# Will this change to a Trainium2 kernel pass its check?

The kernel runs 4 model parts in a row (deberta, fastc, griffin, zamba) on the 8 cores of one Trainium2 chip. It is written with Tile and Bass and kept as a source tree under src/, which a build step joins into one file. The check builds it, runs it in the instruction-level simulator with the race detector on, and compares the outputs with a reference. The source before the change passes.

## The change

~~~diff
--- a/src/common/stream.py
+++ b/src/common/stream.py
@@ -10,7 +10,7 @@
         nc, sem, slot, count = self.k.nc, self.sem[i % SLOTS], self.slots[i % SLOTS], before
         for kind, at, pitch, src in parts:
             if kind == "b":
-                pieces = [(slot[16 * r : 16 * r + 16, at : at + src.shape[2]], src[r]) for r in range(8)]
+                pieces = [(slot[:, at : at + src.shape[2]], src)]
             else:
                 src = src.rearrange("c p n -> p c n") if kind == "a" else src.rearrange("(c p) n -> p c n", p=128)
                 start = at // pitch * pitch
--- a/src/deberta/attention.py
+++ b/src/deberta/attention.py
@@ -10,7 +10,11 @@
             counts.append(heads.scale(k, counts[-1], 0, H, 0, k["mix"], T))
         if h == 10:
             counts.append(heads.turn_back(k, counts[-1], H, 0, k["mix"], k["mixT"], k["rev"], bias, T))
-    heads.attend(k, 0, H, k["keys"], k["values"], k["qT"], pair("p"), pair("pt"), pair("s"), lambda h: k[f"pos{h // 3}"][0:T, h % 3, :], T, between)
+    def pos(h):
+        if h % 3 == 0:
+            k.nc.vector.wait_ge(k.got[4 + h // 3], 48)
+        return k[f"pos{h // 3}"][0:T, h % 3, :]
+    heads.attend(k, 0, H, k["keys"], k["values"], k["qT"], pair("p"), pair("pt"), pair("s"), pos, T, between)
     for i, (lo, w) in enumerate(HALVES):
         begin_rows(k, k.bank(i)[0:T, 0:w], k["x16"][0:T, lo : lo + w], k["row_bo"][:, lo : lo + w], k["ident"])
     n = heads.scale(k, counts[-1], 0, H, 1, k["mix"], T)
--- a/src/deberta/config.py
+++ b/src/deberta/config.py
@@ -8,6 +8,6 @@
 FF = 3072
 EPS = 1e-5
 FIRST = 0
-WK, WV, WQ, WO, UP, DOWN = 0, 1, 2, 3, 4, 8
+WK, WQ, WV, WO, UP, DOWN = 0, 1, 2, 3, 4, 8
 HALVES = ((0, 512), (512, 256))
 
--- a/src/deberta/load.py
+++ b/src/deberta/load.py
@@ -15,12 +15,10 @@
     for name, src in ROWS:
         nc.scalar.dma_start(out=k[name][:], in_=k.ins["deberta_" + src].rearrange("(o f) -> o f", o=1)).then_inc(k.got[3], 16)
     done[(k.got[3], 16 * len(ROWS))] = [k[name][:] for name, _ in ROWS]
-def load_bias(k, done):
+def load_bias(k, j):
     nc, flat = k.nc, k.ins["deberta_pos_bias"]
-    for j in range(4):
-        for row, n, first in windows(k.pid_sp):
-            at = flat[3 * j : 3 * j + 3, bass.ds(768 - n - first, 768)]
-            src = bass.AP(tensor=at.tensor, offset=at.offset, ap=[[1, n], [1535, 3], [1, 768]])
-            nc.sync.dma_start(out=k[f"pos{j}"][T - row - n : T - row, :, :], in_=src).then_inc(k.got[4 + j], 16)
-        done[(k.got[4 + j], 48)] = [k[f"pos{j}"][:]]
+    for row, n, first in windows(k.pid_sp):
+        at = flat[3 * j : 3 * j + 3, bass.ds(768 - n - first, 768)]
+        src = bass.AP(tensor=at.tensor, offset=at.offset, ap=[[1, n], [1535, 3], [1, 768]])
+        nc.sync.dma_start(out=k[f"pos{j}"][T - row - n : T - row, :, :], in_=src).then_inc(k.got[4 + j], 16)
 
--- a/src/deberta/plan.py
+++ b/src/deberta/plan.py
@@ -30,7 +30,7 @@
 MAIN = "x16 qT s0 s1 p0 p1 pt0 pt1 mix mixT norm x1T wide_gm wide_bm row_gm row_bm row_bo row_bdown hidT keys values pos0 pos1 pos2 pos3 y0"
 def loads(ins):
     w = lambda n: ins["deberta_w_" + n]
-    out = [[("", 0, D, w(n)[:, :])] for n in ("k", "v", "q", "o")]
+    out = [[("", 0, D, w(n)[:, :])] for n in ("k", "q", "v", "o")]
     out += [[("", 0, D, w("up")[:, D * j : D * j + D])] for j in range(4)]
     out += [[("", 0, D, w("down")[D * j : D * j + D, :])] for j in range(4)]
     return out
--- a/src/deberta/qkv.py
+++ b/src/deberta/qkv.py
@@ -29,7 +29,7 @@
         mm.then_inc(k.pe, 1)
         out.append(ps)
     return out
-def keys_values(k, n, ws, done):
+def keys(k, n, ws, done):
     p, a, v, g = n
     nc = k.nc
     nc.tensor.wait_ge(k.dve, v - 1)
@@ -40,18 +40,21 @@
         bias = k["cols0"][:, m].unsqueeze(2).to_broadcast([128, 3, OWN])
         nc.vector.wait_ge(k.pe, p + half + 1)
         nc.vector.tensor_tensor(out=k["keys_own"][:, m, :], in0=ps, in1=bias, op=ALU.add).then_inc(k.dve, 1)
+    done[(k.dve, v + 2)] = [k["keys_own"][:]]
+    return p + 2, a, v + 2, g
+def values(k, n, ws, done):
+    p, a, v, g = n
+    nc, w = k.nc, ws.view(FIRST + WV, C, D)
     nc.tensor.wait_ge(ws.sem[WV], 16)
-    w = ws.view(FIRST + WV, C, D)
     for i, (lo, width) in enumerate(((0, 512), (512, 256))):
         ps = k.bank(2 + i)[0:OWN, 0:width]
         for c in range(C):
             mm = nc.tensor.matmul(ps, lhsT=k["xT"][:, c, EDGE : EDGE + OWN], rhs=w[:, c, lo : lo + width], start=c == 0, stop=c == C - 1)
         mm.then_inc(k.pe, 1)
-        nc.scalar.wait_ge(k.pe, p + 3 + i)
+        nc.scalar.wait_ge(k.pe, p + 1 + i)
         nc.scalar.copy(out=k["values_own"][0:OWN, lo : lo + width], in_=ps).then_inc(k.act, 1)
-    done[(k.dve, v + 2)] = [k["keys_own"][:]]
     done[(k.act, a + 2)] = [k["values_own"][:]]
-    return p + 4, a + 2, v + 2, g
+    return p + 2, a + 2, v, g
 def queries(k, n, ws):
     p, a, v, g = n
     nc, b8 = k.nc, k["stat"][:, 56:62]
--- a/src/schedule.py
+++ b/src/schedule.py
@@ -52,21 +52,25 @@
 def deberta(k, ws):
     nc, loads = k.nc, d_plan.loads(k.ins)
     with section(k, "d_keys") as done:
-        for i in range(3):
-            ws.load(i, loads[i], done)
+        ws.load(0, loads[0], done)
+        ws.load(1, loads[1], done)
         k.pid_act, k.pid_sp = nc.scalar.partition_id(), nc.sync.partition_id()
         d_load.load_rows(k, done)
-        d_load.load_bias(k, done)
+        d_load.load_bias(k, 0)
+        ws.load(2, loads[2], done)
         n = build_consts(k)
         n = d_qkv.turn_x(k, n)
-        n = d_qkv.keys_values(k, n, ws, done)
+        n = d_qkv.keys(k, n, ws, done)
         n = d_qkv.queries(k, n, ws)
+        n = d_qkv.values(k, n, ws, done)
         f_load.load_small(k, done)
         close(k, done, n, "ident twice rev ones ones32 half cols0 stat x16 xT qT vrows vrows2 w0 w1 w2 banks0 banks1 banks2 banks3")
     gather(k, k["keys"][:], k["keys_own"][:].rearrange("p m t -> p (m t)"), "R p f -> S p R f")
     gather(k, k["values"][:], k["values_own"][0:96, :], "R (c i) f -> S (R i) c f", c=6)
     with section(k, "d_main") as done:
         nc.sync.wait_ge(k.scored, 1)
+        for j in range(1, 4):
+            d_load.load_bias(k, j)
         for i in range(3, 12):
             ws.load(i, loads[i], done)
         load_rows(k, k["vrows2"], g_load.rows(k) + z_load.rows(k), k.got[3])
@@ -142,7 +146,9 @@
         n = z_fold.fold_in(k, n, ws, (*z_fold.PG, *z_fold.U[0:2]))
         close(k, done, n, "g_h g_upa g_upb g_diaga g_diagb g_sidea g_sideb cols2 g_c half w6 w7 w8 banks0 banks1 banks2")
     gather(k, k["g_ub"][:], k["g_ucb"][0:32, :], "R (b i) t -> S (R i) b t", b=2)
-    gather(k, k["g_ua"][:], k["g_uca"][:], "R p t -> S p R t")
+    receive(k, send(k, k["g_ua"][:], k["g_uca"][:], "R p t -> S p R t"), hold=True)
+    gather(k, k["y1all"][:, :], k["y1"][4:100, :], "R p f -> S (R p) f")
+    k.nc.scalar.dma_start(out=k.outs[1][:, :], in_=k["y1all"][:, :])
     with section(k, "g_recur") as done:
         n = g_gates.gates(k, (0, 0, 0, 0), ws)
         n = g_gates.recur(k, n, done)
~~~

## Review

The diff reorders loads and projections in deberta() of src/schedule.py, splits load_bias per group, and replaces the gather of g_ua by receive with send and hold=True. What do the sections around these hunks contain, and where do y1, y1all and outs[1] stand now?

~~~text
$ cat -n src/schedule.py | sed -n '1,80p'
1	from concourse import bass
2	from src.common import exchange
3	from src.common.arena import BF, Kit
4	from src.common.consts import build_consts, place_consts
5	from src.common.exchange import gather, receive, scatter, send
6	from src.common.section import close, section
7	from src.common.stream import Stream
8	from src.common.vectors import load_rows, turn_rows
9	from src.deberta import attention as d_attention
10	from src.deberta import ffn as d_ffn
11	from src.deberta import load as d_load
12	from src.deberta import plan as d_plan
13	from src.deberta import qkv as d_qkv
14	from src.fastc import attention as f_attention
15	from src.fastc import conv as f_conv
16	from src.fastc import ffn as f_ffn
17	from src.fastc import finish as f_finish
18	from src.fastc import load as f_load
19	from src.fastc import plan as f_plan
20	from src.fastc import qkv as f_qkv
21	from src.fastc.config import F1DOWN, F1UP, F2DOWN, F2UP
22	from src.griffin import gates as g_gates
23	from src.griffin import handover as g_handover
24	from src.griffin import inproj as g_inproj
25	from src.griffin import load as g_load
26	from src.griffin import mlp as g_mlp
27	from src.griffin import outproj as g_outproj
28	from src.griffin import plan as g_plan
29	from src.zamba import fold as z_fold
30	from src.zamba import inproj as z_inproj
31	from src.zamba import load as z_load
32	from src.zamba import outproj as z_outproj
33	from src.zamba import plan as z_plan
34	from src.zamba import ssd as z_ssd
35	LANDING = ("keys", "values", "f_keys", "f_values", "g_h", "g_x1", "g_ua", "g_ub", "g_sa", "g_sb", "g_x2", "g_ss8", "g_hid0", "g_hid1", "g_hid2", "z_x", "z_v0", "z_v1", "z_ss", "y3all")
36	def run(tc, ins, outs, stack):
37	    k = Kit(tc, ins, outs, stack)
38	    place_consts(k)
39	    ws = Stream(k)
40	    d_plan.place(k)
41	    f_plan.place(k)
42	    g_plan.place(k)
43	    z_plan.place(k)
44	    for i in range(3):
45	        k.t[f"y{i}all"] = k.nc.dram_tensor(f"y{i}all", list(outs[i].shape), BF)
46	    stack.enter_context(tc.manual_schedule())
47	    with exchange.open_exchange(k, [k[n] for n in (*LANDING, "y0all", "y1all", "y2all")]):
48	        y0 = deberta(k, ws)
49	        fastc(k, ws, y0)
50	        y2 = griffin(k, ws)
51	        zamba(k, ws, y2)
52	def deberta(k, ws):
53	    nc, loads = k.nc, d_plan.loads(k.ins)
54	    with section(k, "d_keys") as done:
55	        for i in range(3):
56	            ws.load(i, loads[i], done)
57	        k.pid_act, k.pid_sp = nc.scalar.partition_id(), nc.sync.partition_id()
58	        d_load.load_rows(k, done)
59	        d_load.load_bias(k, done)
60	        n = build_consts(k)
61	        n = d_qkv.turn_x(k, n)
62	        n = d_qkv.keys_values(k, n, ws, done)
63	        n = d_qkv.queries(k, n, ws)
64	        f_load.load_small(k, done)
65	        close(k, done, n, "ident twice rev ones ones32 half cols0 stat x16 xT qT vrows vrows2 w0 w1 w2 banks0 banks1 banks2 banks3")
66	    gather(k, k["keys"][:], k["keys_own"][:].rearrange("p m t -> p (m t)"), "R p f -> S p R f")
67	    gather(k, k["values"][:], k["values_own"][0:96, :], "R (c i) f -> S (R i) c f", c=6)
68	    with section(k, "d_main") as done:
69	        nc.sync.wait_ge(k.scored, 1)
70	        for i in range(3, 12):
71	            ws.load(i, loads[i], done)
72	        load_rows(k, k["vrows2"], g_load.rows(k) + z_load.rows(k), k.got[3])
73	        z_load.load_small(k, k.got[3])
74	        done[(k.got[3], 16 * 27)] = [k["vrows2"][:], k["z_wdt"][:], k["z_heads"][:]]
75	        n = d_attention.attend(k, (0, 0, 0, 0))
76	        n = d_ffn.project(k, n, ws)
77	        f_plan.load_behind_deberta(k, ws, done, n)
78	        n = d_ffn.normed(k, n)
79	        n = f_load.turn_small(k, n)
80	        n = d_ffn.ffn(k, n, ws)
~~~

The first 80 lines of src/schedule.py show the old d_keys and d_main order, y1all among the exchange tensors, and a wait on k.scored at line 69 ahead of the loads; y1 and outs[1] stand further on. Following the last hunk in this file: what surrounds the gathers of g_ub and g_ua, and where is y1 gathered in the old source?

~~~text
$ cat -n src/schedule.py | sed -n '81,160p'
81	        close(k, done, n, d_plan.MAIN + " " + f_plan.PREPARED + " ident rev ones half cols0 stat banks0 banks1 banks2 banks3")
82	    return send(k, k["y0all"][:, :], k["y0"][4:100, :], "R p f -> S (R p) f")
83	def fastc(k, ws, y0):
84	    with section(k, "f_first") as done:
85	        nc, loads = k.nc, g_plan.loads(k.ins)
86	        n = f_ffn.first_norm(k, (0, 0, 0, 0))
87	        n = f_ffn.half_step(k, n, 24, ws, "f1", F1UP, F1DOWN, k["y0"])
88	        n = f_load.diagonals(k, n)
89	        for i in range(2):
90	            nc.sync.wait_ge(k.upped, 32 + 8 * i)
91	            ws.load(24 + i, loads[i], done)
92	        nc.sync.wait_ge(k.pe, n[0])
93	        ws.load(26, loads[2], done)
94	        ws.load(27, loads[3], done)
95	        n = f_ffn.normed(k, n, 6, True, "a")
96	        n = f_qkv.qkv(k, n, ws, done)
97	        nc.sync.wait_ge(k.pe, n[0])
98	        ws.load(28, loads[4], done)
99	        n = turn_rows(k, n, k["vrows2"], k["cols2"], 7)
100	        n = g_load.constants(k, n)
101	        close(k, done, n, f_plan.FIRST_PART + " vrows2 cols2 g_c ident twice ones half stat w5 banks0 banks1 banks2 banks3")
102	    receive(k, y0, hold=True)
103	    k.nc.scalar.dma_start(out=k.outs[0][:, :], in_=k["y0all"][:, :])
104	    gather(k, k["f_keys"][:], k["f_keys_own"][:].rearrange("p m t -> p (m t)"), "R p f -> S p R f")
105	    gather(k, k["f_values"][:], k["f_values_own"][0:96, :], "R (c i) f -> S (R i) c f", c=6)
106	    with section(k, "f_main") as done:
107	        k.nc.gpsimd.memset(k["fu2"][:], 0.0).then_inc(k.pool, 1)
108	        n = f_attention.attend(k, (0, 0, 0, 1), ws)
109	        z_loads = z_plan.loads(k)
110	        nc.sync.wait_ge(k.pe, n[0])
111	        ws.load(29, loads[5], done)
112	        n = f_ffn.normed(k, n, 0, False, "c")
113	        n = f_conv.gated(k, n, ws)
114	        nc.sync.wait_ge(k.pe, n[0])
115	        ws.load(30, z_loads[0], done)
116	        n = f_conv.convolve(k, n, ws)
117	        nc.sync.wait_ge(k.pe, n[0])
118	        ws.load(31, z_loads[1], done)
119	        n = f_ffn.normed(k, n, 1, False, "f2")
120	        n = f_ffn.half_step(k, n, 40, ws, "f2", F2UP, F2DOWN, k["fx"])
121	        n = g_load.fold_in(k, n, ws)
122	        n = g_load.diagonals(k, n)
123	        n = g_load.fold_mlp(k, n, ws)
124	        for i in range(2):
125	            nc.sync.wait_ge(k.upped, 48 + 8 * i)
126	            ws.load(32 + i, z_loads[2 + i], done)
127	        nc.sync.wait_ge(k.pe, n[0])
128	        for i in range(2):
129	            ws.load(34 + i, z_loads[4 + i], done)
130	        n = f_finish.finish(k, n)
131	        n = g_handover.prepare(k, n, done)
132	        close(k, done, n, f_plan.MAIN + " g_diaga g_diagb cols2 ident twice ones half stat w0 w3 w4 banks0 banks1 banks2 banks3")
133	    gather(k, k["g_h"][:], k["g_hs"][:], "R p c t -> S p R c t")
134	    scatter(k, k["g_x1"][:], k["g_xs"][:], "R p S t -> S p R t")
135	    gather(k, k["y1all"][:, :], k["y1"][4:100, :], "R p f -> S (R p) f")
136	    k.nc.sync.dma_start(out=k.outs[1][:, :], in_=k["y1all"][:, :])
137	def griffin(k, ws):
138	    with section(k, "g_in") as done:
139	        n = g_inproj.branches(k, (0, 0, 0, 0), ws, done)
140	        k.nc.sync.wait_ge(k.pe, n[0])
141	        ws.load(36, z_plan.loads(k)[6], done)
142	        n = z_fold.fold_in(k, n, ws, (*z_fold.PG, *z_fold.U[0:2]))
143	        close(k, done, n, "g_h g_upa g_upb g_diaga g_diagb g_sidea g_sideb cols2 g_c half w6 w7 w8 banks0 banks1 banks2")
144	    gather(k, k["g_ub"][:], k["g_ucb"][0:32, :], "R (b i) t -> S (R i) b t", b=2)
145	    gather(k, k["g_ua"][:], k["g_uca"][:], "R p t -> S p R t")
146	    with section(k, "g_recur") as done:
147	        n = g_gates.gates(k, (0, 0, 0, 0), ws)
148	        n = g_gates.recur(k, n, done)
149	        n = z_load.constants(k, n)
150	        n = z_fold.fold_in(k, n, ws, (*z_fold.U[2:], *z_fold.Z[0:1]))
151	        names = " ".join(f"g_{x}{t}" for x in ("u", "uc", "keep", "ti", "root", "trail", "side") for t in "ab")
152	        close(k, done, n, names + " w1 g_c z_heads z_headf z_eps z_skip z_tri z_diag ident cols2 w7 w8 w9 w10 banks0 banks1")
153	    gather(k, k["g_sb"][:], k["g_gsb"][0:32, :], "R (b i) t -> S (R i) b t", b=2)
154	    gather(k, k["g_sa"][:], k["g_gsa"][:], "R p t -> S p R t")
155	    with section(k, "g_out") as done:
156	        n = g_outproj.project(k, (0, 0, 0, 0), ws, done)
157	        close(k, done, n, "g_sa g_sb g_x1 g_x2T g_sq g_c cols2 ones ones32 w2 banks3")
158	    gather(k, k["g_x2"][:], k["g_x2b"][:], "R p t -> S p R t")
159	    gather(k, k["g_ss8"][:], k["g_ssrow"][:], "R p t -> S (R p) t")
160	    for m in range(3):
~~~

Lines 135-136 of src/schedule.py already gather y1 into y1all and copy it to outs[1] by nc.sync, and no hunk removes them, so the added lines repeat both. The diff calls receive, send and gather of src/common/exchange.py: which semaphores and waits do these use, and what orders a landing against an earlier reader?

~~~text
$ cat -n src/common/exchange.py | sed -n '1,80p'
1	from contextlib import contextmanager
2	ALL = [list(range(8))]
3	TRANSFERS = 24
4	@contextmanager
5	def open_exchange(k, landing):
6	    with k.tc.collective(replica_groups=ALL, shared_outs=[t[:] for t in landing], sems=TRANSFERS) as cc:
7	        k.cc, k.sent = cc, 0
8	        yield
9	def next_sem(k):
10	    k.sent += 1
11	    return k.cc.sems[k.sent - 1]
12	def send(k, dst, src, pattern, **sizes):
13	    sem = next_sem(k)
14	    return sem, k.cc.remote_dma_broadcast_einops(dst, src, remote_sem=sem, repeat=pattern, sizes=sizes or None), dst
15	def receive(k, ticket, hold=False):
16	    sem, n, dst = ticket
17	    k.cc.wait_inc(sem, n, acquire=[dst], block_collective=hold)
18	def gather(k, dst, src, pattern, **sizes):
19	    receive(k, send(k, dst, src, pattern, **sizes))
20	def scatter(k, dst, src, pattern):
21	    sem = next_sem(k)
22	    n = k.cc.remote_dma_broadcast_einops(dst, src, remote_sem=sem, rearrange=pattern)
23	    k.cc.wait_inc(sem, n, acquire=[dst])
~~~

Lines 3-23 of src/common/exchange.py show that each transfer takes the next of 24 semaphores and that a wait acquires dst. The added gather of y1 takes one more than before. From the end of the last read of src/schedule.py: how many transfers do the remaining lines spend, and does anything later touch y1all or outs[1]?

~~~text
$ cat -n src/schedule.py | sed -n '158,215p'
158	    gather(k, k["g_x2"][:], k["g_x2b"][:], "R p t -> S p R t")
159	    gather(k, k["g_ss8"][:], k["g_ssrow"][:], "R p t -> S (R p) t")
160	    for m in range(3):
161	        with section(k, f"g_hidden{m}") as done:
162	            n = g_mlp.hidden(k, (0, 0, 0, 0), m, ws, done)
163	            more = (" g_ss8 ones32 g_c banks3", "", " z_wdt w9 w10 cols2")[m]
164	            if m == 2:
165	                n = z_fold.fold_in(k, n, ws, (*z_fold.Z[1:], *z_fold.DT))
166	            close(k, done, n, f"g_x2 g_rs g_gate g_gel w3 w4 banks{m}" + more)
167	        gather(k, k[f"g_hid{m}"][:], k[f"g_hid{m}own"][:], "R p t -> S p R t")
168	    with section(k, "g_down") as done:
169	        n = g_mlp.down(k, (0, 0, 0, 0), ws, done)
170	        close(k, done, n, "g_hid0 g_hid1 g_hid2 g_x2T y2T g_c ones32 ident w5 banks2 banks3")
171	    gather(k, k["z_x"][:], k["y2T"][:, 0:256], "R p t -> S p R t")
172	    return send(k, k["y2all"][:, :], k["y2rows"][:], "R p j f -> S (j p) (R f)")
173	def zamba(k, ws, y2):
174	    with section(k, "z_mix") as done:
175	        n = z_inproj.project(k, (0, 0, 0, 0), ws)
176	        n = z_ssd.mix(k, n, done)
177	        names = "z_x z_sq z_rs z_gate z_tmp z_up z_val z_put z_get z_link z_fade z_m z_ssown z_s z_diag z_tri z_skip z_headf z_eps z_wdt ones"
178	        close(k, done, n, names + " w6 w7 w9 banks0 banks1 banks2 banks3")
179	    for i in range(2):
180	        gather(k, k[f"z_v{i}"][:], k[f"z_own{i}"][:], "R p h t -> S p R h t")
181	    gather(k, k["z_ss"][:], k["z_ssown"][:], "R p i -> S p R i")
182	    receive(k, y2)
183	    mine = k["y2all"][0:256, bass.ds((k.pid_act % 4) * 256, 256)].rearrange("(j p) n -> p j n", p=128)
184	    k.nc.scalar.dma_start(out=k["z_res"][:], in_=mine)
185	    k.nc.scalar.dma_start(out=k.outs[2][:, :], in_=k["y2all"][:, :])
186	    with section(k, "z_out") as done:
187	        n = z_fold.fold_out(k, (0, 0, 0, 0), ws)
188	        n = z_outproj.project(k, n, ws)
189	        close(k, done, n, "z_v0 z_v1 z_ss z_s z_res y3 half cols2 w11 w0 banks0 banks1")
190	    gather(k, k["y3all"][:], k["y3"][:], "R p j n -> S p R j n")
191	    out = k.outs[3].rearrange("(j p) (r n) -> p r j n", p=128, n=256)
192	    for j in range(2):
193	        (k.nc.sync, k.nc.scalar)[j].dma_start(out=out[:, :, j, :], in_=k["y3all"][:, :, j, :])
~~~

The read of src/common/exchange.py left open where the source y1 of the repeated gather lies and until when it stays live. Lines 130-135 of src/schedule.py fill and send it before g_in; the added gather runs after g_in. Which lines of src/ name y1, y1all or the plan lists that place and close them?

~~~text
$ grep -rnE '\by1\b|y1all|z_x16|"y[0-3]"|def place|\.place\(|g_uca|g_ucb' src
src/griffin/handover.py:8:    nc, st, y1 = k.nc, k["stat"], k["y1"][0:T, :]
src/griffin/handover.py:16:    nc.scalar.activation(out=k["fnorm"][0:T, :], in_=y1, func=ACT.Square, accum_out=st[0:T, 0:1]).then_inc(k.act, 1)
src/griffin/handover.py:18:    own = turn(y1, 5)
src/griffin/handover.py:24:    nc.vector.tensor_scalar(out=k["fnorm"][0:T, :], in0=y1, scalar1=st[0:T, 2:3], scalar2=None, op0=ALU.mult).then_inc(k.dve, 1)
src/griffin/inproj.py:34:    nc.vector.tensor_copy(out=k["g_uca"][:], in_=k.bank(4)).then_inc(k.dve, 1)
src/griffin/inproj.py:36:    nc.scalar.copy(out=k["g_ucb"][0:B, :], in_=k.bank(5)[0:B, :]).then_inc(k.act, 1)
src/griffin/inproj.py:37:    done[(k.dve, v + 3)] = [k["g_uca"][:]]
src/griffin/inproj.py:38:    done[(k.act, a + 1)] = [k["g_ucb"][:]]
src/griffin/plan.py:3:def place(k):
src/griffin/plan.py:19:    ("g_uca", (128, N), BF),
src/griffin/plan.py:20:    ("g_ucb", (128, N), BF),
src/deberta/plan.py:3:def place(k):
src/deberta/plan.py:6:    k.place_all(LAST, [("stat", (128, 64), F32), ("y0", (128, D), BF), ("vrows", (128, 128), BF), ("vrows1", (128, 128), BF), ("vrows2", (128, 128), BF)])
src/deberta/ffn.py:39:    return norm.finish_rows(k, n, k["y0"][0:T, :], lambda f: k.ps[2][0:T, f], k["s0"][0:T, :], k["wide_gm"][0:T, :], k["wide_bm"][0:T, :], parts)
src/schedule.py:40:    d_plan.place(k)
src/schedule.py:41:    f_plan.place(k)
src/schedule.py:42:    g_plan.place(k)
src/schedule.py:43:    z_plan.place(k)
src/schedule.py:47:    with exchange.open_exchange(k, [k[n] for n in (*LANDING, "y0all", "y1all", "y2all")]):
src/schedule.py:82:    return send(k, k["y0all"][:, :], k["y0"][4:100, :], "R p f -> S (R p) f")
src/schedule.py:87:        n = f_ffn.half_step(k, n, 24, ws, "f1", F1UP, F1DOWN, k["y0"])
src/schedule.py:135:    gather(k, k["y1all"][:, :], k["y1"][4:100, :], "R p f -> S (R p) f")
src/schedule.py:136:    k.nc.sync.dma_start(out=k.outs[1][:, :], in_=k["y1all"][:, :])
src/schedule.py:144:    gather(k, k["g_ub"][:], k["g_ucb"][0:32, :], "R (b i) t -> S (R i) b t", b=2)
src/schedule.py:145:    gather(k, k["g_ua"][:], k["g_uca"][:], "R p t -> S p R t")
src/schedule.py:190:    gather(k, k["y3all"][:], k["y3"][:], "R p j n -> S p R j n")
src/common/arena.py:25:    def place(self, name, shape, dtype, offset):
src/common/arena.py:33:    def place_all(self, start, table):
src/common/arena.py:35:            self.place(name, shape, dtype, start)
src/common/stream.py:6:        self.slots = [k.place(f"w{i}", (128, SLOT // 2), BF, RING + SLOT * i) for i in range(SLOTS)]
src/common/consts.py:3:def place_consts(k):
src/build.py:181:    def place(name):
src/fastc/plan.py:3:def place(k):
src/fastc/plan.py:5:    k.place("f_rows", (128, 2, D), BF, LAST + 5248)
src/fastc/plan.py:32:    ("y1", (128, D), BF),
src/fastc/plan.py:36:MAIN = "fx ftmp fnorm fhT fhid f_qT fu fu2 fsig fmix fmixT wide_g wide_b f_p0 f_p1 f_pt0 f_pt1 y1 f_keys f_values f_diag f_rows edge cols1"
src/fastc/finish.py:7:    return norm.finish_rows(k, n, k["y1"][0:T, :], lambda f: ps[:, f], k["ftmp"][0:T, :], k["wide_g"][0:T, :], k["wide_b"][0:T, :], [slice(0, D)])
src/fastc/ffn.py:19:    x = k["y0"][0:T, 0:D]
src/zamba/plan.py:4:def place(k):
src/zamba/plan.py:8:    k.place("z_diag", (128, TAPS * TILES, 128), BF, GA + 17920)
(43 lines in all)
~~~

The remaining lines of src/schedule.py spend 13 transfers after the g_ua gather; lines 66, 67, 82, 104, 105, 133-135, 144 and 145 spend 10, so 23 become 24, which fits TRANSFERS. The grep puts y1 in src/fastc/plan.py line 32 and in the MAIN list closed at line 132 of src/schedule.py. Where does y1 lie by offset?

~~~text
$ cat -n src/fastc/plan.py | sed -n '1,60p'
1	from src.common.arena import BF, F32, GB, LAST, WORK
2	from src.fastc.config import BLOCKS, C, D, FF, FIRST, OWN, ROWS, T, TAPS
3	def place(k):
4	    k.place_all(LAST + 2560, [("rope", (128, 4, T), F32), ("rot", (128, 128), BF), ("fropein", (128, 2, 32), BF), ("frope4", (128, 2, 4, 32), BF)])
5	    k.place("f_rows", (128, 2, D), BF, LAST + 5248)
6	    k.place_all(GB, [("f_keys", (128, 8, C * OWN), BF), ("f_values", (128, BLOCKS, D), BF), ("f_diag", (128, TAPS * C, 128), BF)])
7	    end = k.place_all(WORK, OWN_TENSORS)
8	    assert end <= LAST, end - WORK
9	OWN_TENSORS = [
10	    ("fx", (128, D), BF),
11	    ("ftmp", (128, D), F32),
12	    ("fnorm", (128, D), BF),
13	    ("fhT", (128, C, T), BF),
14	    ("fhid", (128, FF // 128, T), BF),
15	    ("fraw", (128, 2, C, T), BF),
16	    ("ft1", (128, C, T), F32),
17	    ("ft2", (128, C, T), F32),
18	    ("f_qT", (128, C, T), BF),
19	    ("f_keys_own", (128, C, OWN), BF),
20	    ("f_values_own", (128, D), BF),
21	    ("fu", (128, C, T), BF),
22	    ("fu2", (128, C, T), BF),
23	    ("fsig", (128, C, T), F32),
24	    ("fmix", (128, D), BF),
25	    ("fmixT", (128, C, T), BF),
26	    ("wide_g", (128, D), F32),
27	    ("wide_b", (128, D), F32),
28	    ("f_p0", (128, 768), BF),
29	    ("f_p1", (128, 768), BF),
30	    ("f_pt0", (128, BLOCKS, T), BF),
31	    ("f_pt1", (128, BLOCKS, T), BF),
32	    ("y1", (128, D), BF),
33	]
34	PREPARED = "vrows1 fropein frope4 cols1 rope rot"
35	FIRST_PART = "y0 fx fnorm fhT fhid fraw ft1 ft2 f_qT f_diag f_rows cols1 rope rot"
36	MAIN = "fx ftmp fnorm fhT fhid f_qT fu fu2 fsig fmix fmixT wide_g wide_b f_p0 f_p1 f_pt0 f_pt1 y1 f_keys f_values f_diag f_rows edge cols1"
37	def row(k, name):
38	    i = ROWS.index(name)
39	    at = 32 * (i % 3)
40	    return k["f_rows"][at : at + 1, i // 3, :]
41	def loads(ins):
42	    w = lambda n: ins["fastc_w_" + n]
43	    n = C * D
44	    out = [[("", 0, 1024, w("f1up")[:, 1024 * j : 1024 * j + 1024])] for j in range(2)]
45	    out += [[("", 0, D, w("f1down")[1024 * j : 1024 * j + 1024, :])] for j in range(2)]
46	    out += [[("", 0, D, w("q")[:, :]), ("", n, D, w("k")[:, :])], [("", 0, D, w("v")[:, :]), ("", n, D, w("o")[:, :])]]
47	    out += [[("", 0, 1024, w("pw1")[:, :])], [("", 0, D, w("pw2")[:, :])]]
48	    out += [[("", 0, 1024, w("f2up")[:, 1024 * j : 1024 * j + 1024])] for j in range(2)]
49	    out += [[("", 0, D, w("f2down")[1024 * j : 1024 * j + 1024, :])] for j in range(2)]
50	    return out
51	def load_behind_deberta(k, ws, done, n):
52	    nc, parts = k.nc, loads(k.ins)
53	    for i in range(3):
54	        ws.load(FIRST + i, parts[i], done)
55	    nc.sync.wait_ge(k.pe, n[0])
56	    ws.load(FIRST + 3, parts[3], done, 16)
57	    for j in range(4):
58	        nc.sync.wait_ge(k.upped, 6 * j + 6)
59	        ws.load(FIRST + 4 + j, parts[4 + j], done, 16)
60	    nc.sync.wait_ge(k.pe, n[0] + 5)
~~~

The grep puts g_uca and g_ucb at lines 19-20 of src/griffin/plan.py, whose place function starts at line 3, and z_diag in src/zamba/plan.py. Do griffin tiles lie by offset where src/fastc/plan.py puts y1?

~~~text
$ cat -n src/griffin/plan.py | sed -n '1,75p'
1	from src.common.arena import BF, F32, GA, GB, LAST, WORK
2	from src.griffin.config import A, B, CH, FF, KC, N, PART, TAPS
3	def place(k):
4	    k.place_all(GA, [("g_h", (128, 8, 4, PART), BF), ("g_sa", (128, 8, N), BF), ("g_sb", (128, 2, N), BF), ("g_x1", (128, 8, PART), BF)])
5	    k.place_all(GB, [("g_ua", (128, 8, N), BF), ("g_ub", (128, 2, N), BF)])
6	    k.place_all(GB, [("g_x2", (128, 8, N), BF), ("g_ss8", (8, N), F32), ("g_hid2", (128, 8, N), BF)])
7	    k.place_all(GA, [("g_hid0", (128, 8, N), BF), ("g_hid1", (128, 8, N), BF)])
8	    top = k.place_all(WORK + 34304, [("g_diaga", (128, TAPS, A), BF), ("g_diagb", (128, TAPS, B), BF), ("g_hs", (128, 4, PART), BF), ("g_xs", (128, 8, PART), BF), ("g_c", (128, 16), F32)])
9	    assert top <= LAST, top - WORK
10	    end = k.place_all(WORK, OWN_TENSORS)
11	    assert end <= WORK + 34304, end - WORK
12	    k.place_all(WORK + 2 * 1056 + 4 * 1024, MLP_TENSORS)
13	    k.place_all(LAST - 2048, [("y2T", (128, N), BF), ("y2rows", (128, 4, 128), BF)])
14	OWN_TENSORS = [
15	    ("g_upa", (128, N + 4), BF),
16	    ("g_upb", (128, N + 4), BF),
17	    ("g_sidea", (128, N), BF),
18	    ("g_sideb", (128, N), BF),
19	    ("g_uca", (128, N), BF),
20	    ("g_ucb", (128, N), BF),
21	    ("g_keepa", (128, N), F32),
22	    ("g_keepb", (128, N), F32),
23	    ("g_tia", (128, N), F32),
24	    ("g_tib", (128, N), F32),
25	    ("g_roota", (128, N), F32),
26	    ("g_rootb", (128, N), F32),
27	    ("g_traila", (128, N), BF),
28	    ("g_trailb", (128, N), BF),
29	    ("g_gsa", (128, N), BF),
30	    ("g_gsb", (128, N), BF),
31	    ("g_x2T", (128, N), F32),
32	    ("g_x2b", (128, N), BF),
33	    ("g_sq", (128, N), BF),
34	    ("g_ssrow", (1, N), F32),
35	]
36	MLP_TENSORS = [("g_rs", (128, N), F32), ("g_gate", (128, N), F32), ("g_gel", (128, N), F32), *[(f"g_hid{m}own", (128, N), BF) for m in range(3)]]
37	def channel_rows(at, w, pitch):
38	    by_core = w.rearrange("(r a) n -> r a n", a=CH)
39	    out = [("a", at, pitch, by_core[:, 0:A, :])]
40	    return out + [("b", at + (8 + i) * pitch, pitch, by_core[:, A + 16 * i : A + 16 * i + 16, :]) for i in range(2)]
41	def loads(ins):
42	    w = lambda n: ins["griffin_w_" + n][:, :]
43	    out = [[("", 0, A, w("u")[:, 0:A]), ("", 8 * A, A, w("y")[:, 0:A]), ("", 16 * A, 2 * B, w("u")[:, A:CH]), ("", 16 * A + B, 2 * B, w("y")[:, A:CH])]]
44	    r, i = w("r"), w("i")
45	    at = 2 * KC * A
46	    out += [channel_rows(0, r[:, 0:A], A) + channel_rows(KC * A, i[:, 0:A], A) + channel_rows(at, r[:, A:CH], 2 * B) + channel_rows(at + B, i[:, A:CH], 2 * B)]
47	    out += [channel_rows(0, w("o"), 128)]
48	    out += [[("", 0, FF, w("mgate"))], [("", 0, FF, w("mup"))], [("", 0, 128, w("mdown"))]]
49	    return out
~~~

The plans of fastc and griffin give tile tables by base; what the bases are and how close hands a tile over decide whether y1 is still readable after g_in. Line 132 of src/schedule.py closes y1 before line 135 sends it. What do section and close in src/common/section.py, imported at line 6, do with closed tiles?

~~~text
$ cat -n src/common/section.py | sed -n '1,60p'
1	from contextlib import contextmanager
2	@contextmanager
3	def section(k, name):
4	    done = {}
5	    with k.tc.tile_critical(name=name, done=done):
6	        yield done
7	def close(k, done, n, names):
8	    tensors = [k[name] for name in names.split()]
9	    for sem, count in zip((k.pe, k.act, k.dve, k.pool), n):
10	        if count:
11	            done.setdefault((sem, count), []).extend(t[:] for t in tensors)
~~~

Lines 3-11 of src/common/section.py show that close registers engine counts per tile and leaves offsets alone, so y1 was sent after its close before too. Hazards now open: y1all refilled against readers, PSUM banks of values after queries, counts of the b pieces, pos waits. Which banks and waits does src/deberta/qkv.py, from the diff, use?

~~~text
$ cat -n src/deberta/qkv.py | sed -n '1,80p'
1	from concourse import mybir
2	from src.deberta.config import C, D, EDGE, FIRST, OWN, T, WK, WQ, WV
3	ALU = mybir.AluOpType
4	VECTORS = 54
5	def turn_x(k, n):
6	    p, a, v, g = n
7	    nc = k.nc
8	    ps, cols = k.bank16(7)[:, 0 : C * T], k.bank16(6)[:, 0:VECTORS]
9	    nc.tensor.wait_ge(k.pool, g)
10	    nc.tensor.wait_ge(k.got[0], 48)
11	    for c in range(C):
12	        mm = nc.tensor.transpose(ps[:, c * T : c * T + T], k["x16"][0:T, c * 128 : c * 128 + 128], k["ident"][0:T, 0:T])
13	    mm.then_inc(k.pe, 1)
14	    nc.vector.wait_ge(k.pe, p + 1)
15	    nc.vector.tensor_copy(out=k["xT"][:], in_=ps.rearrange("p (c t) -> p c t", t=T)).then_inc(k.dve, 1)
16	    nc.tensor.wait_ge(k.got[1], 96)
17	    nc.tensor.transpose(cols, k["vrows"][0:VECTORS, :], k["ident"][0:VECTORS, 0:VECTORS]).then_inc(k.pe, 1)
18	    nc.vector.wait_ge(k.pe, p + 2)
19	    nc.vector.tensor_copy(out=k["cols0"][:, 0:VECTORS], in_=cols).then_inc(k.dve, 1)
20	    return p + 2, a, v + 2, g
21	def by_feature(k, w, lo, n, bank):
22	    nc, out = k.nc, []
23	    for half in range(2):
24	        ps = k.bank(bank + half)[:, 0 : 3 * n].rearrange("p (m t) -> p m t", t=n)
25	        for m in range(3):
26	            for c in range(C):
27	                f = (3 * half + m) * 128
28	                mm = nc.tensor.matmul(ps[:, m, :], lhsT=w[:, c, f : f + 128], rhs=k["xT"][:, c, lo : lo + n], start=c == 0, stop=c == C - 1)
29	        mm.then_inc(k.pe, 1)
30	        out.append(ps)
31	    return out
32	def keys_values(k, n, ws, done):
33	    p, a, v, g = n
34	    nc = k.nc
35	    nc.tensor.wait_ge(k.dve, v - 1)
36	    nc.tensor.wait_ge(ws.sem[WK], 16)
37	    nc.vector.wait_ge(k.dve, v)
38	    for half, ps in enumerate(by_feature(k, ws.view(FIRST + WK, C, D), EDGE, OWN, 0)):
39	        m = slice(3 * half, 3 * half + 3)
40	        bias = k["cols0"][:, m].unsqueeze(2).to_broadcast([128, 3, OWN])
41	        nc.vector.wait_ge(k.pe, p + half + 1)
42	        nc.vector.tensor_tensor(out=k["keys_own"][:, m, :], in0=ps, in1=bias, op=ALU.add).then_inc(k.dve, 1)
43	    nc.tensor.wait_ge(ws.sem[WV], 16)
44	    w = ws.view(FIRST + WV, C, D)
45	    for i, (lo, width) in enumerate(((0, 512), (512, 256))):
46	        ps = k.bank(2 + i)[0:OWN, 0:width]
47	        for c in range(C):
48	            mm = nc.tensor.matmul(ps, lhsT=k["xT"][:, c, EDGE : EDGE + OWN], rhs=w[:, c, lo : lo + width], start=c == 0, stop=c == C - 1)
49	        mm.then_inc(k.pe, 1)
50	        nc.scalar.wait_ge(k.pe, p + 3 + i)
51	        nc.scalar.copy(out=k["values_own"][0:OWN, lo : lo + width], in_=ps).then_inc(k.act, 1)
52	    done[(k.dve, v + 2)] = [k["keys_own"][:]]
53	    done[(k.act, a + 2)] = [k["values_own"][:]]
54	    return p + 4, a + 2, v + 2, g
55	def queries(k, n, ws):
56	    p, a, v, g = n
57	    nc, b8 = k.nc, k["stat"][:, 56:62]
58	    nc.vector.tensor_scalar(out=b8, in0=k["cols0"][:, 6:12], scalar1=0.125, scalar2=None, op0=ALU.mult).then_inc(k.dve, 1)
59	    nc.vector.wait_ge(k.dve, v + 1)
60	    nc.tensor.wait_ge(ws.sem[WQ], 16)
61	    for half, ps in enumerate(by_feature(k, ws.view(FIRST + WQ, C, D), 0, T, 4)):
62	        m = slice(3 * half, 3 * half + 3)
63	        nc.vector.wait_ge(k.pe, p + half + 1)
64	        bias = b8[:, m].unsqueeze(2).to_broadcast([128, 3, T])
65	        nc.vector.scalar_tensor_tensor(out=k["qT"][:, m, :], in0=ps[:, :, ::-1], scalar=0.125, in1=bias, op0=ALU.mult, op1=ALU.add).then_inc(k.dve, 1)
66	    return p + 2, a, v + 3, g
~~~

Lines 24, 38, 46 and 61 of src/deberta/qkv.py put keys in banks 0-1, values in 2-3, queries in 4-5, and values waits on p + 1 + i from the p it receives, so the reorder holds. Open: the repeated y1 gather, which follows the g_ua receive with hold=True. Where do lib/concourse lines decide block_collective, acquire and the ordering of landings?

~~~text
$ grep -rnE 'block_collective|def wait_inc|acquire=|shared_outs|def remote_dma_broadcast_einops|def collective\b' lib/concourse
(library or docs, not printed)
~~~

The grep pointed to lib/concourse/open_sends.py line 656, which names block_collective in a message, and to bass.py line 811; it did not show where a landing is ordered against earlier readers. What does the check around line 656 of open_sends.py demand of a second send into a destination such as y1all?

~~~text
$ cat -n lib/concourse/open_sends.py | sed -n '602,681p'
(library or docs, not printed)
~~~

Lines 602-681 of lib/concourse/open_sends.py concern descriptor-ring resets under open sends; they did not show what a second send into y1all must wait for. Still open is whether a peer's landing is ordered behind the local copy of line 136 of src/schedule.py. What do the docs/ pages say about peers, landings and reuse of a destination?

~~~text
$ grep -rnE 'shared_outs|remote_dma.*(race|order|peer|reader|reuse|again|twice)|(peer|other core|remote|landing).*(reuse|again|twice|second|overwrit|still read|race|ready|barrier)|wait_inc' docs
(library or docs, not printed)
~~~

Line 87 of docs/trainium-docs/programming-models/02-tile.md, on the reuse of a pool's bytes, asks that the signal allowing other cores to write a tile name that tile, in its release= (for remote_sem_update synchronizes= serves too) or in the shared_outs of tc.collective; it does not speak of a second write into y1all. Line 47 of src/schedule.py lists y1all in shared_outs at the opening; no release showed before the second y1 gather. b pieces, pos waits and detector coverage stay open. Does the check report the overwrite of y1all?

## Verdict

1. The change splits the d_keys work, defers pos1-pos3, merges the b pieces, and adds a gather of y1 with a second copy to outs[1] after g_ua. It deletes neither line 135 nor line 136 of src/schedule.py, so y1all is filled twice.
2. Transfers rise from 23 to 24, within TRANSFERS (src/common/exchange.py line 3).
3. PSUM: src/deberta/qkv.py uses banks 0-1 for keys, 2-3 for values and 4-5 for queries (lines 24, 38, 46, 61). Values waits from the p it receives, so that reorder holds.
4. Before, each peer wrote y1all once, covered by shared_outs (line 47), and line 136 read it after arrival. Now peers write it again while that nc.sync copy may still read. hold=True on g_ua waits for arrivals on the sending core; exchange.py lines 12-17 show no release from the core that reads. Among the lines read, y1all is listed for peers' writes at the opening alone.
5. The source y1 of the second send is in src/fastc/plan.py line 32; the griffin tables were read, but constants were not, so overlap stays open as a bad read.
6. Still open: the shape and count of the b piece, the engine that reads pos, clearing of got, and whether Tile orders the two outs[1] copies.
7. The heaviest risk is step 4: a peer's second landing likely overlaps the local read of y1all, a data race.

Forecast: data race.

## The check

~~~text
tile_stack_deberta_fastc_griffin_zamba.py: 40 modules, 1799 lines
E   concourse.bass_interp.WorkerRaceCondition: Worker process crashed during simulation: 2 (exit code 1), 3 (exit code 1), 4 (exit code 1), 5 (exit code 1), 6 (exit code 1), 7 (exit code 1), 8 (exit code 1)
E   Worker 2 raised bass_rust.RaceCondition: Multi-core race on y1all: prior op issued by core 1, current op issued by core 0 (detected on core 1)
E   WRITE(y1all) without proper synchronization with prior op READ(y1all) that updates DMAHW1_88 to 16, but this WRITE only waited on DMAHW1_88 >= 0. The prior op is SDMA packets on HWDGE queue of SP (qSPDynamicHW) engines 0,1,2,3,4,5,6,7,8,9,10,11,12,13,14,15 (#94 on engine 0).
E   Prior Instruction I-2246 :  SP DMACopy wait:S[DMAHOSTGEN0_88]>=48 out=[dt.bfloat16@out_1_set:[[24576, 16], [1, 24576]]] in=[dt.bfloat16@y1all_set:[[24576, 16], [1, 24576]]] queue=qSPDynamicHW mode=Copy oob_is_err=True cce_op=AluOpType.bypass single_packet=False ant_dge_precooked=False  update:S[DMAHW1_88]+=16 layer=timed_kernel
E   Current Instruction I-2366 :  PL RemoteDMABroadcastHostgenTriggerAnt wait:S[DMAHW1_88]>=16 out=[dt.bfloat16@y1all_set:[[1, 1], [1, 393216]]] in=[dt.bfloat16@timed_kernel/y1_179_set+2048:[[512, 96], [1, 512]]] contiguous_bytes=1024 remote_sem=144 remote_sem_name=collective_10_88 local_sem_update=SyncUpdate(sync_type='semaphore', id=166, ant_name='DMAHOSTGEN3_88', update_mode='sem-add-imm', update_value=16, update_reg=None) src_stride_d=0 src_stride_i=262144 src_stride_j=0 dst_stride_s=98304 dst_stride_i=1024 dst_stride_j=0 dim_i=96 dim_j=1 dst_shared=False cce=0 cce_dtype=0 replica_group_size=8 port_peer_only=False  layer=timed_kernel
E   Prior READ AP: PhysicalAccessPattern(ap=[[24576, 16], [1, 24576]], offset=0, dtype=dt.bfloat16, dynamic_ap_info=None, memref='y1all', memsetref='y1all_set', shape_register=None, bass_ap=None)
E   Current WRITE AP: PhysicalAccessPattern(ap=[[512, 96], [1, 512]], offset=0, dtype=dt.bfloat16, dynamic_ap_info=None, memref='y1all', memsetref='y1all_set', shape_register=None, bass_ap=None)
E   Shadow view of prior READ:1590
E   Shadow view of current WRITE:1576
E   Prior Instruction Traceback:
E     File "test_sim_stack_deberta_fastc_griffin_zamba.py", line 1161, in test_tile_stack_deberta_fastc_griffin_zamba
E       _rtest()
E     File "test_sim_stack_deberta_fastc_griffin_zamba.py", line 867, in test_tile_stack_deberta_fastc_griffin_zamba
E       _ret = tile_stack_deberta_fastc_griffin_zamba_kernel(tc, ins, outs)
E     File "src/main.py:11, in tile_stack_deberta_fastc_griffin_zamba_kernel
E       schedule__run(tc, ins, outs, stack)
E     File "src/schedule.py:49, in schedule__run
E       schedule__fastc(k, ws, y0)
E     File "src/schedule.py:140, in schedule__fastc
E       k.nc.sync.dma_start(out=k.outs[1][:, :], in_=k["y1all"][:, :])
E   Current Instruction Traceback:
E     File "test_sim_stack_deberta_fastc_griffin_zamba.py", line 1161, in test_tile_stack_deberta_fastc_griffin_zamba
E       _rtest()
E     File "test_sim_stack_deberta_fastc_griffin_zamba.py", line 867, in test_tile_stack_deberta_fastc_griffin_zamba
E       _ret = tile_stack_deberta_fastc_griffin_zamba_kernel(tc, ins, outs)
E     File "src/main.py:11, in tile_stack_deberta_fastc_griffin_zamba_kernel
E       schedule__run(tc, ins, outs, stack)
E     File "src/schedule.py:50, in schedule__run
E       y2 = schedule__griffin(k, ws)
E     File "src/schedule.py:150, in schedule__griffin
E       common_exchange__gather(k, k["y1all"][:, :], k["y1"][4:100, :], "R p f -> S (R p) f")
E     File "src/common/exchange.py:19, in common_exchange__gather
E       common_exchange__receive(k, common_exchange__send(k, dst, src, pattern, **sizes))
E     File "src/common/exchange.py:14, in common_exchange__send
E       return sem, k.cc.remote_dma_broadcast_einops(dst, src, remote_sem=sem, repeat=pattern, sizes=sizes or None), dst
E     File "concourse/tile.py", line 989, in remote_dma_broadcast_einops
E     File "concourse/bass.py", line 830, in remote_dma_broadcast_einops
E   (The other workers' errors are in this exception's `raised`, and on stderr.)
1 failed
~~~

## Finding the cause

The check names a read of y1all by SP on core 1 at line 140 of src/schedule.py, hit by core 0's second send at line 150, so the answer is yes. Removing the early pair leaves the late gather to read y1 after g_in. What do lines 126-156 of the changed file hold exactly?

~~~text
$ cat -n src/schedule.py | sed -n '126,156p'
126	        n = g_load.diagonals(k, n)
127	        n = g_load.fold_mlp(k, n, ws)
128	        for i in range(2):
129	            nc.sync.wait_ge(k.upped, 48 + 8 * i)
130	            ws.load(32 + i, z_loads[2 + i], done)
131	        nc.sync.wait_ge(k.pe, n[0])
132	        for i in range(2):
133	            ws.load(34 + i, z_loads[4 + i], done)
134	        n = f_finish.finish(k, n)
135	        n = g_handover.prepare(k, n, done)
136	        close(k, done, n, f_plan.MAIN + " g_diaga g_diagb cols2 ident twice ones half stat w0 w3 w4 banks0 banks1 banks2 banks3")
137	    gather(k, k["g_h"][:], k["g_hs"][:], "R p c t -> S p R c t")
138	    scatter(k, k["g_x1"][:], k["g_xs"][:], "R p S t -> S p R t")
139	    gather(k, k["y1all"][:, :], k["y1"][4:100, :], "R p f -> S (R p) f")
140	    k.nc.sync.dma_start(out=k.outs[1][:, :], in_=k["y1all"][:, :])
141	def griffin(k, ws):
142	    with section(k, "g_in") as done:
143	        n = g_inproj.branches(k, (0, 0, 0, 0), ws, done)
144	        k.nc.sync.wait_ge(k.pe, n[0])
145	        ws.load(36, z_plan.loads(k)[6], done)
146	        n = z_fold.fold_in(k, n, ws, (*z_fold.PG, *z_fold.U[0:2]))
147	        close(k, done, n, "g_h g_upa g_upb g_diaga g_diagb g_sidea g_sideb cols2 g_c half w6 w7 w8 banks0 banks1 banks2")
148	    gather(k, k["g_ub"][:], k["g_ucb"][0:32, :], "R (b i) t -> S (R i) b t", b=2)
149	    receive(k, send(k, k["g_ua"][:], k["g_uca"][:], "R p t -> S p R t"), hold=True)
150	    gather(k, k["y1all"][:, :], k["y1"][4:100, :], "R p f -> S (R p) f")
151	    k.nc.scalar.dma_start(out=k.outs[1][:, :], in_=k["y1all"][:, :])
152	    with section(k, "g_recur") as done:
153	        n = g_gates.gates(k, (0, 0, 0, 0), ws)
154	        n = g_gates.recur(k, n, done)
155	        n = z_load.constants(k, n)
156	        n = z_fold.fold_in(k, n, ws, (*z_fold.U[2:], *z_fold.Z[0:1]))
~~~

The late gather reads y1, whose byte range depends on WORK and the alignment of place_all in src/common/arena.py, which the earlier grep listed. Which constants and rounding does that file set, so that y1 can be compared with the tiles written during g_in?

~~~text
$ cat -n src/common/arena.py | sed -n '1,70p'
1	from concourse import mybir
2	BF = mybir.dt.bfloat16
3	F32 = mybir.dt.float32
4	U8 = mybir.dt.uint8
5	SLOT = 9216
6	SLOTS = 12
7	RING = 0
8	CONST = RING + SLOT * SLOTS
9	GA = CONST + 4096
10	GB = GA + 24576
11	WORK = GB + 24576
12	LAST = WORK + 41312
13	END = WORK + 48896
14	class Kit:
15	    def __init__(self, tc, ins, outs, stack):
16	        self.tc, self.nc, self.ins, self.outs = tc, tc.nc, ins, outs
17	        self.base = -(-self.nc.sbuf_base // 32) * 32
18	        stack.enter_context(self.nc.sbuf_tensor("arena", [128, END], U8))
19	        self.ps = [self.nc.alloc_psum_tensor(f"banks{i}", [128, 1024], F32) for i in range(4)]
20	        self.t = {f"banks{i}": ps for i, ps in enumerate(self.ps)}
21	        self.pe, self.act, self.dve, self.pool = (tc.alloc_semaphore("count_" + n) for n in ("pe", "act", "dve", "pool"))
22	        for name in ("scored", "topped", "exped", "turned", "copied0", "copied1", "mixed", "upped", "acted"):
23	            setattr(self, name, tc.alloc_semaphore(name))
24	        self.got = [tc.alloc_semaphore(f"got{i}") for i in range(8)]
25	    def place(self, name, shape, dtype, offset):
26	        size = 4 if dtype == F32 else 2
27	        width = size
28	        for n in shape[1:]:
29	            width *= n
30	        assert offset % 32 == 0 and offset + width <= END, (name, offset, width)
31	        self.t[name] = self.nc.alloc_sbuf_tensor_at(name, list(shape), dtype, offset=self.base + offset)
32	        return self.t[name]
33	    def place_all(self, start, table):
34	        for name, shape, dtype in table:
35	            self.place(name, shape, dtype, start)
36	            width = 4 if dtype == F32 else 2
37	            for n in shape[1:]:
38	                width *= n
39	            start += -(-width // 32) * 32
40	        return start
41	    def __getitem__(self, name):
42	        return self.t[name]
43	    def bank(self, i):
44	        return self.ps[i // 2][:, (i % 2) * 512 : (i % 2) * 512 + 512]
45	    def bank16(self, i):
46	        return self.bank(i).bitcast(BF)
~~~

Tiles of zamba can also lie near y1. Which tiles does src/zamba/plan.py place, and at which bases, so that a write over y1 ahead of the late gather can be ruled in or out?

~~~text
$ cat -n src/zamba/plan.py | sed -n '1,60p'
1	from concourse import bass
2	from src.common.arena import BF, F32, GA, GB, LAST, WORK
3	from src.zamba.config import CH, E, H, N, OWN, TAPS, TILES
4	def place(k):
5	    k.place_all(LAST + 5248 + 2048, [("z_wdt", (128, 16, H), BF), ("z_heads", (128, 3, H), BF)])
6	    k.place_all(GB, [("z_x", (128, 8, N), BF), ("y3all", (128, 8, 2, OWN), BF)])
7	    k.place_all(GA, [("z_v0", (128, 8, 2, N), BF), ("z_v1", (128, 8, 2, N), BF), ("z_ss", (128, 8, 2), F32)])
8	    k.place("z_diag", (128, TAPS * TILES, 128), BF, GA + 17920)
9	    k.place_all(WORK + 28736, [("z_tri", (128, 2, N), F32), ("z_skip", (128, H, E), BF), ("z_headf", (128, 3, H), F32), ("z_eps", (128, 2), F32)])
10	    end = k.place_all(WORK, OWN_TENSORS)
11	    assert end <= WORK + 28736, end - WORK
12	    k.place("z_m", (128, H, 384), BF, WORK)
13	OWN_TENSORS = [
14	    ("z_sq", (128, 8, N), BF),
15	    ("z_rs", (128, N), F32),
16	    ("z_gate", (128, H, N), BF),
17	    ("z_tmp", (128, H, N), F32),
18	    ("z_up", (128, TILES, N + 4), BF),
19	    ("z_val", (128, 2, CH), BF),
20	    ("z_put", (128, N), BF),
21	    ("z_get", (128, N), BF),
22	    ("z_link", (128, 384), F32),
23	    ("z_fade", (128, 2, 384), F32),
24	    ("z_own0", (128, 2, N), BF),
25	    ("z_own1", (128, 2, N), BF),
26	    ("z_ssown", (128, 2), F32),
27	    ("z_s", (128, 96), F32),
28	    ("y3", (128, 2, OWN), BF),
29	    ("z_res", (128, 2, OWN), BF),
30	]
31	def group_columns(pid):
32	    return 4096 + (pid // 4) * 128, 4352 + (pid // 4) * 128
33	def loads(k):
34	    w = lambda n: k.ins["zamba_w_" + n]
35	    pid = k.pid_sp
36	    out = [[("", i * 16 * 128, 128, w("u")[:, bass.ds(at, 128)]) for i, at in enumerate(group_columns(pid))]]
37	    u, z = w("u")[:, bass.ds(pid * CH, CH)], w("z")[:, :]
38	    out += [[("", 0, CH, a[1024 * j : 1024 * j + 1024, :])] for a in (u, z) for j in range(2)]
39	    return out + [[("", 0, OWN, w("o")[2048 * j : 2048 * j + 2048, :])] for j in range(2)]
~~~

Lines 5-13 of src/common/arena.py give LAST as WORK + 41312. Griffin's OWN_TENSORS, with g_upa first, begin at WORK; the sizes in the fastc config, still unread, set y1's exact offset. Those lines do not close the other open hazards. How does src/common/stream.py, changed by the diff, now count and shape the b piece?

~~~text
$ cat -n src/common/stream.py | sed -n '1,50p'
1	from src.common.arena import BF, RING, SLOT, SLOTS
2	class Stream:
3	    def __init__(self, k):
4	        self.k = k
5	        self.sem = [k.tc.alloc_semaphore(f"weights{i}") for i in range(SLOTS)]
6	        self.slots = [k.place(f"w{i}", (128, SLOT // 2), BF, RING + SLOT * i) for i in range(SLOTS)]
7	    def view(self, i, chunks, width):
8	        return self.slots[i % SLOTS][:, 0 : chunks * width].rearrange("p (c n) -> p c n", n=width)
9	    def load(self, i, parts, done, before=0):
10	        nc, sem, slot, count = self.k.nc, self.sem[i % SLOTS], self.slots[i % SLOTS], before
11	        for kind, at, pitch, src in parts:
12	            if kind == "b":
13	                pieces = [(slot[:, at : at + src.shape[2]], src)]
14	            else:
15	                src = src.rearrange("c p n -> p c n") if kind == "a" else src.rearrange("(c p) n -> p c n", p=128)
16	                start = at // pitch * pitch
17	                dst = slot[:, start : start + src.shape[1] * pitch].rearrange("p (c n) -> p c n", n=pitch)
18	                pieces = [(dst[:, :, at - start : at - start + src.shape[2]], src)]
19	            for out, piece in pieces:
20	                nc.sync.dma_start(out=out, in_=piece).then_inc(sem, 16)
21	                count += 16
22	        done.pop((sem, before), None)
23	        done[(sem, count)] = [slot[:]]
24	        return count
~~~

The semaphore pool of src/common/arena.py line 24 holds got0 to got7, and the changed pos loads count on got[4 + j]. Which lines of src/ increment, wait for or clear these semaphores, and which waits on stream semaphores use counts that the merged b piece would change?

~~~text
$ grep -rnE 'got\[|ws\.sem|pos\{|, 8 \* 16|sem_clear|\.counts?\[' src
src/deberta/plan.py:5:    k.place_all(GB, [(f"pos{j}", (128, 3, D), BF) for j in range(4)] + [(n, (1, D), BF) for n in ("row_bo", "row_bdown", "row_gm", "row_bm")])
src/deberta/attention.py:15:            k.nc.vector.wait_ge(k.got[4 + h // 3], 48)
src/deberta/attention.py:16:        return k[f"pos{h // 3}"][0:T, h % 3, :]
src/deberta/ffn.py:10:    k.nc.tensor.wait_ge(ws.sem[WO], 16)
src/deberta/ffn.py:26:            k.nc.tensor.wait_ge(ws.sem[UP + h // C], 16)
src/deberta/ffn.py:30:            k.nc.tensor.wait_ge(ws.sem[DOWN + h // C], 16)
src/deberta/load.py:11:        nc.scalar.dma_start(out=k["x16"][row : row + n, :], in_=x[bass.ds(first, n), :]).then_inc(k.got[0], 16)
src/deberta/load.py:14:        nc.scalar.dma_start(out=k["vrows"][at : at + src.shape[0], :], in_=src).then_inc(k.got[1], 16)
src/deberta/load.py:16:        nc.scalar.dma_start(out=k[name][:], in_=k.ins["deberta_" + src].rearrange("(o f) -> o f", o=1)).then_inc(k.got[3], 16)
src/deberta/load.py:17:    done[(k.got[3], 16 * len(ROWS))] = [k[name][:] for name, _ in ROWS]
src/deberta/load.py:23:        nc.sync.dma_start(out=k[f"pos{j}"][T - row - n : T - row, :, :], in_=src).then_inc(k.got[4 + j], 16)
src/deberta/qkv.py:10:    nc.tensor.wait_ge(k.got[0], 48)
src/deberta/qkv.py:16:    nc.tensor.wait_ge(k.got[1], 96)
src/deberta/qkv.py:36:    nc.tensor.wait_ge(ws.sem[WK], 16)
src/deberta/qkv.py:48:    nc.tensor.wait_ge(ws.sem[WV], 16)
src/deberta/qkv.py:63:    nc.tensor.wait_ge(ws.sem[WQ], 16)
src/schedule.py:76:        load_rows(k, k["vrows2"], g_load.rows(k) + z_load.rows(k), k.got[3])
src/schedule.py:77:        z_load.load_small(k, k.got[3])
src/schedule.py:78:        done[(k.got[3], 16 * 27)] = [k["vrows2"][:], k["z_wdt"][:], k["z_heads"][:]]
src/fastc/load.py:12:    load = lambda out, src: nc.scalar.dma_start(out=out, in_=src).then_inc(k.got[2], 16)
src/fastc/load.py:26:    done[(k.got[2], SMALL)] = [k[name][:] for name in ("vrows1", "f_rows", "edge", "fropein")]
~~~

The diff moves the pos wait onto the vector engine inside the function handed to heads.attend. The engine that reads pos has not been seen. Which lines of src/ define attend, and where is between called?

~~~text
$ grep -rnE 'def attend|bias|between|def turn_back|def scale' src/common
src/common/norm.py:45:def scale_turned(k, n, out, rows, chunks, gain, bias):
src/common/norm.py:52:        nc.vector.tensor_scalar(out=out[:, at, :], in0=ps, scalar1=gain[:, at : at + 1], scalar2=bias[:, at : at + 1], op0=ALU.mult, op1=ALU.add).then_inc(k.dve, 1)
src/common/norm.py:54:        nc.scalar.activation(out=out[:, at, :], in_=ps, func=ACT.Identity, scale=gain[:, at : at + 1], bias=bias[:, at : at + 1]).then_inc(k.act, 1)
src/common/norm.py:67:def finish_rows(k, n, out, x, tmp, gain, bias, parts):
src/common/norm.py:76:        nc.vector.scalar_tensor_tensor(out=out[:, f], in0=tmp[:, f], scalar=s[0:T, 15:16], in1=bias[:, f], op0=ALU.mult, op1=ALU.add).then_inc(k.dve, 1)
src/common/mlp.py:1:def up(k, n, b, blocks, chunks, weights, xT, hid, func, bias, T):
src/common/mlp.py:14:        nc.scalar.activation(out=hid[:, h, :], in_=ps, func=func, bias=bias[:, h : h + 1]).then_inc(k.acted, 1)
src/common/heads.py:7:def attend(k, q, heads, keys, values, qT, p, pt, neg, pos, T, between):
src/common/heads.py:35:            out=out, in_=blocks(src), func=ACT.Exp, bias=st[0:T, h : h + 1], scale=1.0 if pos is None else -1.0, accum_out=st[0:T, 16 + h : 17 + h]
src/common/heads.py:69:        between(h)
src/common/heads.py:71:def scale(k, n, q, heads, i, mix, T):
src/common/heads.py:83:def turn_back(k, n, heads, i, mix, mixT, turn, bias, T):
src/common/heads.py:93:    nc.vector.tensor_tensor(out=mixT[:, m, :], in0=ps, in1=bias[:, m].unsqueeze(2).to_broadcast([128, per, T]), op=ALU.add).then_inc(k.dve, 1)
~~~

Stream.load registers the merged b count in done at line 23, and the grep shows no ws.sem wait in griffin; the vector wait on pos is at line 15 of src/deberta/attention.py, its reader at heads.py was not shown. For the offset of y1: which values does src/fastc/config.py give T, OWN, BLOCKS, FF and TAPS?

~~~text
$ grep -rnE '^[A-Z_0-9, ]+ = ' src/fastc/config.py
1:D = 512
2:H = 8
3:E = 64
4:OWN = 96
5:EDGE = 4
6:T = OWN + 2 * EDGE
7:C = D // 128
8:FF = 2048
9:TAPS = 9
10:EPS = 1e-5
11:FIRST = 12
12:F1UP, F1DOWN, QK, VO, PW1, PW2, F2UP, F2DOWN = 0, 2, 4, 5, 6, 7, 8, 10
13:BLOCKS = 768 // 128
14:COLS = dict(g_f1=0, b_f1=4, g_a=8, b_a=12, b_q=16, b_k=20, b_v=24, g_c=28, b_c=32, b_pw1=36, g_dw=44, b_dw=48, g_f2=52, b_f2=56, b_f1up=60, b_f2up=76, taps=92)
15:ROWS = ("b_f1down", "b_o", "b_pw2", "b_f2down", "g_out", "b_out")
~~~

The sizes from src/fastc/config.py set where y1 lies. The late send reads it after g_in, whose first step is branches of src/griffin/inproj.py, line 143 of src/schedule.py. Which tiles do its lines write, so that a write over y1 before the late send can be named or ruled out?

~~~text
$ cat -n src/griffin/inproj.py | sed -n '1,45p'
1	from concourse import mybir
2	from src.griffin.config import A, B, N, PART, TAPS
3	from src.griffin.load import column, in_views
4	ALU = mybir.AluOpType
5	ACT = mybir.ActivationFunctionType
6	def project(k, w, bank, count):
7	    nc, ps = k.nc, k.bank(bank)[0:count, :]
8	    for c in range(4):
9	        nc.tensor.matmul(ps[:, 0 : 5 * PART], lhsT=w[:, c, :], rhs=k["g_h"][:, 0:5, c, :], start=c == 0, stop=c == 3)
10	    for c in range(4):
11	        mm = nc.tensor.matmul(ps[:, 5 * PART :], lhsT=w[:, c, :], rhs=k["g_h"][:, 5, c, 0 : N - 5 * PART], start=c == 0, stop=c == 3)
12	    mm.then_inc(k.pe, 1)
13	    return ps
14	def branches(k, n, ws, done):
15	    p, a, v, g = n
16	    nc = k.nc
17	    ua, ya, both = in_views(ws)
18	    for name in ("g_upa", "g_upb"):
19	        nc.gpsimd.memset(k[name][:, 0:3], 0.0).then_inc(k.pool, 1)
20	    ps_u = project(k, ua, 0, A)
21	    ps_b = project(k, both, 1, 2 * B)
22	    nc.vector.wait_ge(k.pe, p + 1)
23	    nc.vector.tensor_scalar(out=k["g_upa"][:, 3 : N + 3], in0=ps_u, scalar1=column(k, "b_u", 0), scalar2=None, op0=ALU.add).then_inc(k.dve, 1)
24	    nc.vector.wait_ge(k.pe, p + 2)
25	    nc.vector.tensor_scalar(out=k["g_upb"][0:B, 3 : N + 3], in0=ps_b[0:B, :], scalar1=column(k, "b_u", 1), scalar2=None, op0=ALU.add).then_inc(k.dve, 1)
26	    nc.tensor.wait_ge(k.pool, g + 2)
27	    for tile, (name, size) in enumerate((("a", A), ("b", B))):
28	        ps = k.bank(4 + tile)[0:size, :]
29	        nc.tensor.wait_ge(k.dve, v + 1 + tile)
30	        for j in range(TAPS):
31	            mm = nc.tensor.matmul(ps, lhsT=k["g_diag" + name][0:size, j, :], rhs=k["g_up" + name][0:size, j : j + N], start=j == 0, stop=j == TAPS - 1)
32	        mm.then_inc(k.pe, 1)
33	    nc.vector.wait_ge(k.pe, p + 3)
34	    nc.vector.tensor_copy(out=k["g_uca"][:], in_=k.bank(4)).then_inc(k.dve, 1)
35	    nc.scalar.wait_ge(k.pe, p + 4)
36	    nc.scalar.copy(out=k["g_ucb"][0:B, :], in_=k.bank(5)[0:B, :]).then_inc(k.act, 1)
37	    done[(k.dve, v + 3)] = [k["g_uca"][:]]
38	    done[(k.act, a + 1)] = [k["g_ucb"][:]]
39	    nc.scalar.wait_ge(k.dve, v + 2)
40	    nc.scalar.activation(out=k["g_sideb"][0:B, :], in_=ps_b[B : 2 * B, :], func=ACT.Gelu_apprx_tanh, bias=column(k, "b_y", 1)).then_inc(k.act, 1)
41	    ps_y = project(k, ya, 2, A)
42	    nc.scalar.wait_ge(k.pe, p + 5)
43	    nc.scalar.activation(out=k["g_sidea"][:], in_=ps_y, func=ACT.Gelu_apprx_tanh, bias=column(k, "b_y", 0)).then_inc(k.act, 1)
44	    nc.scalar.activation(out=k["g_c"][0:1, 9:10], in_=k["half"][0:1, 0:1], func=ACT.Exp).then_inc(k.act, 1)
45	    return p + 5, a + 4, v + 3, g + 2
~~~

The sizes put y1 at WORK + 30720 to 31744; branches writes g_up, g_uc and g_side tiles, which src/griffin/plan.py ends by WORK + 34304 at the latest. The z_tri tile starts at WORK + 28736 in src/zamba/plan.py, and constants runs in g_recur after the late send. What does 02-tile.md around line 120 make a section entry wait for?

~~~text
$ cat -n docs/trainium-docs/programming-models/02-tile.md | sed -n '114,140p'
(library or docs, not printed)
~~~

The docs lines name work that a section without done awaits by default at its entry, while z_tri over y1 depends on who writes it in g_recur. Lines 155 of src/schedule.py and 9 of src/zamba/plan.py name constants and z_tri. Which lines of src/zamba write z_tri or z_skip, and on which engines?

~~~text
$ grep -rnE 'z_tri|z_skip|^N |^[A-Z, ]*N[A-Z, ]* = |def constants' src/zamba
src/zamba/config.py:1:N = 256
src/zamba/config.py:8:OWN = 256
src/zamba/inproj.py:76:    nc, s, tri = k.nc, k["z_s"], k["z_tri"]
src/zamba/plan.py:9:    k.place_all(WORK + 28736, [("z_tri", (128, 2, N), F32), ("z_skip", (128, H, E), BF), ("z_headf", (128, 3, H), F32), ("z_eps", (128, 2), F32)])
src/zamba/ssd.py:6:RUN, OUT = (1, 2, 4, 6), (3, 5, 7, 8)
src/zamba/ssd.py:17:            mm = nc.tensor.matmul(k.bank(2 + h % 2)[:, 0:N], lhsT=da, rhs=k["z_tri"][:, i, :], start=i == 0, stop=i == 1)
src/zamba/ssd.py:33:        out, m, skip = k.bank(6 + h % 2)[:, 0:N], k["z_m"][:, h, :], k["z_skip"][:, h, :]
src/zamba/load.py:21:def constants(k, n):
src/zamba/load.py:30:        nc.vector.tensor_scalar(out=k["z_skip"][:, h, :], in0=k["ident"][:], scalar1=headf[:, 2, h : h + 1], scalar2=None, op0=ALU.mult).then_inc(k.dve, 1)
src/zamba/load.py:34:    nc.gpsimd.memset(k["z_tri"][:], 1.0).then_inc(k.pool, 1)
src/zamba/load.py:37:        tri = k["z_tri"][:, i, :]
~~~

Line 120 of 02-tile.md, on sections without done, names some of the work awaited by default at entry; whether anything orders y1 in a section with done was not settled. src/zamba/load.py lines 30-37 write z_skip and z_tri in g_recur, over bytes of y1. Does the kernel pass once the early gather and copy are gone?

The message names core 1's SP read of y1all, the copy to outs[1] at src/schedule.py line 140, and core 0's Pool RemoteDMABroadcastHostgenTriggerAnt of the gather at line 150, which writes y1all on core 1. Lines 139-140 fill y1all and copy it out; lines 150-151 do both again. The second send waits for core 0's DMAHW1_88 >= 16, and no signal tells it that core 1's own copy has reached DMAHW1_88 of 16. The change added lines 150-151 behind g_ua, and kept 139-140. Deleting the early pair leaves one gather into y1all, covered by shared_outs at the opening, and one copy.

~~~diff
--- a/src/schedule.py
+++ b/src/schedule.py
@@ -136,8 +136,6 @@
         close(k, done, n, f_plan.MAIN + " g_diaga g_diagb cols2 ident twice ones half stat w0 w3 w4 banks0 banks1 banks2 banks3")
     gather(k, k["g_h"][:], k["g_hs"][:], "R p c t -> S p R c t")
     scatter(k, k["g_x1"][:], k["g_xs"][:], "R p S t -> S p R t")
-    gather(k, k["y1all"][:, :], k["y1"][4:100, :], "R p f -> S (R p) f")
-    k.nc.sync.dma_start(out=k.outs[1][:, :], in_=k["y1all"][:, :])
 def griffin(k, ws):
     with section(k, "g_in") as done:
         n = g_inproj.branches(k, (0, 0, 0, 0), ws, done)
~~~

The race on y1all should go, because one send per core writes it and one copy reads it after arrival. The kernel likely passes; a remaining risk is a write of z_tri or z_skip in g_recur over y1 while the late send still reads it.

~~~text
tile_stack_deberta_fastc_griffin_zamba.py: 40 modules, 1797 lines
Relative error of output 0 in the simulator: 3.781e-03
Relative error of output 1 in the simulator: 5.708e-03
Relative error of output 2 in the simulator: 8.512e-03
Relative error of output 3 in the simulator: 9.633e-03
1 passed
~~~

## Why

The change adds a gather of y1 into y1all and a copy to outs[1] after the g_ua exchange, while the earlier pair stays (lines 139-140 of the changed src/schedule.py). The first run raised RaceCondition on y1all: core 0's second send, from line 150, writes y1all on core 1, where the SP copy from line 140 reads it. That copy raises DMAHW1_88 to 16, but the detector credits the send with only DMAHW1_88 >= 0; the >= 16 printed on the send likely concerns core 0's own copy. With lines 139-140 deleted the check passed; gather and copy went together, so neither is isolated.

In these runs, a second gather into y1all, unordered with a peer's copy from it, failed; one gather followed by one copy held, whether before g_in or after g_ua.

Read before the verdict: src/schedule.py:1-80, src/schedule.py:81-160, src/common/exchange.py:1-80, src/schedule.py:158-215, src/fastc/plan.py:1-60, src/griffin/plan.py:1-75, src/common/section.py:1-60, src/deberta/qkv.py:1-80, lib/concourse/open_sends.py:602-681.
